# Will this change to a Trainium2 kernel pass its check?

The kernel runs 3 model parts in a row (electra, cnx2, lstm) on the 8 cores of one Trainium2 chip. It is written with Tile and Bass and kept as a source tree under src/, which a build step joins into one file. The check builds it, runs it in the instruction-level simulator with the race detector on, and compares the outputs with a reference. The source before the change passes.

## The change

~~~diff
--- a/src/common/arena.py
+++ b/src/common/arena.py
@@ -21,6 +21,8 @@
             start += nbytes(shape, dtype)
         assert start <= TOTAL, (plan[-1][0], start)
         return start
+    def share(self, name, shape, dtype):
+        self.at[name] = self.nc.dram_tensor(name, list(shape), dtype, addr_space="Shared")
     def __getitem__(self, name):
         return self.at[name]
     def pair_of(self, ap):
--- a/src/common/exchange.py
+++ b/src/common/exchange.py
@@ -10,11 +10,11 @@
         self.sent = Line(env.tc, f"{self.name}_out{len(self.outs) or ''}", env.nc.gpsimd.remote_dma_broadcast_local_sem_inc)
         self.outs.append(self.sent)
         env.transfers.append(self.sent)
-    def send(self, env, dst, src, kind, pattern, **sizes):
+    def send(self, env, dst, src, kind, pattern, shared=False, **sizes):
         if self.renew and self.sent.n:
             self.own(env)
         env.nc.gpsimd.remote_dma_broadcast_einops(dst, src, self.arrived.sem, self.sent.sem, sizes=sizes or None, **{kind: pattern})
-        self.arrived.n += ARRIVED
+        self.arrived.n += ARRIVED * (2 if shared else 1)
         self.sent.n += self.sent.step
         return self.arrived.n
     def close(self, s, dst, src):
--- a/src/common/map.py
+++ b/src/common/map.py
@@ -14,6 +14,7 @@
     work = max(a.stack(bridge, electra.FRONT), a.stack(bridge, electra.BACK), a.stack(state, cnx2.WORK))
     cweights = a.stack(work, cnx2.WEIGHTS)
     assert a.stack(work, lstm.POST) <= cweights
-    end = a.stack(cweights, lstm.RECUR + lstm.STORED)
-    assert end <= TOTAL
+    assert a.stack(cweights, lstm.RECUR) <= TOTAL
+    for t in electra.SHARED + lstm.SHARED:
+        a.share(*t)
 
--- a/src/electra/leave.py
+++ b/src/electra/leave.py
@@ -34,7 +34,7 @@
         i, self.i = self.i, self.i + 1
         a, cols = self.env.arena, slice(128 * i, 128 * i + 128)
         s.need(self.env.nc.gpsimd, "e_y0")
-        self.mail.send(self.env, a["e_y0all"][:, :, cols], a["e_y0"][:, cols], "repeat", "R p f -> S p R f")
+        self.mail.send(self.env, a["e_y0all"][:, :, cols], a["e_y0"][:, cols], "repeat", "R p f -> S p R f", shared=True)
         if i == 3:
             self.mail.close(s, ["e_y0all"], ["e_y0"])
 def store(env):
--- a/src/electra/plan.py
+++ b/src/electra/plan.py
@@ -22,5 +22,6 @@
     ("e_nT", (128, 4, KEEP), BF16), ("e_hid", (128, 16, KEEP), BF16),
 ]
 ROWS = [("e_rows", (1, 6, D), BF16)]
-KEPT = [("e_y0", (KEEP, D), BF16), ("e_y0all", (KEEP, HEADS, D), BF16)]
+KEPT = [("e_y0", (KEEP, D), BF16)]
+SHARED = [("e_y0all", (KEEP, HEADS, D), BF16)]
 
--- a/src/lstm/last.py
+++ b/src/lstm/last.py
@@ -2,12 +2,11 @@
 from concourse.alu_op_type import AluOpType as Op
 from src.common.exchange import Mail
 from src.common.pe import linger, transpose
-from src.lstm.config import SLOTS, UNITS
-from src.lstm.post import HALF, Post
+from src.lstm.config import SLOTS
+from src.lstm.post import Post
 Act = mybir.ActivationFunctionType
-BLOCK = 64
 class Last(Post):
-    banks = {"project": (0, 0), "flip": (0, 1), "up": (0, 0), "turn": ((1, 1), (0, 1), (1, 1)), "down": ((3, 0), (2, 0), (2, 1)), "total": ((3, 1), (0, 0))}
+    banks = {"project": (0, 0), "flip": (0, 1), "up": (0, 0), "turn": ((1, 1), (0, 1), (1, 0)), "down": ((3, 0), (2, 0), (2, 1)), "total": (0, 0)}
     root = "act"
     def __init__(self, *args):
         super().__init__(*args)
@@ -36,6 +35,11 @@
         if end == SLOTS:
             self.note("up", (s.pe, s.pe(mm)))
             s.done(s.pe, s.pe.n, "l_X", "l_wmup")
+    def scale(self):
+        super().scale()
+        a, s, r = self.a, self.s, self.r
+        m = s.dve(self.nc.vector.tensor_scalar_mul(a["l_diag"][0:r, 0:r], a["ident"][0:r, 0:r], a["l_mv"][0:r, self.ring, 2:3]))
+        self.note("diag", (s.dve, m))
     def finish(self):
         a, nc, s, r, i = self.a, self.nc, self.s, self.r, self.ring
         ps, mv = a.banks[self.banks["up"][0]][0:r, self.banks["up"][1], :], a["l_mv"][0:r, i, :]
@@ -43,38 +47,38 @@
         self.need(nc.vector, "up", "scale")
         self.before("turned", nc.vector, 2)
         self.before("hid_read", nc.scalar, 2)
+        self.before("hid_read", nc.vector, 2)
         for e in (nc.scalar, nc.vector):
             self.before("p_sent", e, 2)
-        s.need(nc.vector, "l_sums")
-        z = []
-        for c in cols:
-            zf = s.dve(nc.vector.scalar_tensor_tensor(out=a["l_zf"][0:r, c], in0=a["l_sums"][0:r, c], scalar=mv[:, 0:1], in1=ps[:, c], op0=Op.mult, op1=Op.add))
-            s.dve.hold(nc.vector, zf)
-            z.append(s.dve(nc.vector.tensor_scalar_mul(a["l_z"][0:r, i, c], a["l_zf"][0:r, c], mv[:, 2:3])))
-        s.give(self.banks["up"], s.dve, zf)
-        hid = [self.hidden(m, cols[m], z[m]) for m in range(2)]
+        s.need(nc.vector, "l_sums", "l_bmup")
+        s.need(nc.scalar, "l_bmup")
+        z = [s.dve(nc.vector.scalar_tensor_tensor(out=a["l_z"][0:r, i, c], in0=a["l_sums"][0:r, c], scalar=mv[:, 0:1], in1=ps[:, c], op0=Op.mult, op1=Op.add)) for c in cols]
+        s.give(self.banks["up"], s.dve, z[2])
+        self.need(nc.tensor, "diag")
+        hid = [self.hidden(m, cols[m], z[m]) for m in range(3)]
         self.env.stream.hold(nc.tensor, "l_wmdown")
         banks = [s.take(bank)[0:r, :] for bank in self.banks["down"]]
         for m in range(3):
-            if m == 1:
-                hid.append(self.hidden(2, cols[2], z[2]))
-            s.act.hold(nc.tensor, hid[m])
-            w = a["l_wmdown"][:, m, :].rearrange("p (s n f) -> p n s f", s=8, n=3)
+            hid[m][0].hold(nc.tensor, hid[m][1])
             for n in range(3):
-                mm = nc.tensor.matmul(banks[n].rearrange("p (s f) -> p s f", s=8), lhsT=a["l_hid"][:, i, m, 0:r], rhs=w[:, n], start=m == 0, stop=m == 2)
+                mm = nc.tensor.matmul(banks[n], lhsT=a["l_hid"][:, i, m, 0:r], rhs=a["l_wmdown"][:, m, 512 * n:512 * n + 512], start=m == 0, stop=m == 2)
                 if m == 2:
                     self.leave(n, banks[n], s.pe(mm))
-        s.done(s.pe, s.pe.n, "l_hid", "l_wmdown", "l_z", "ident")
+        s.done(s.pe, s.pe.n, "l_hid", "l_wmdown", "l_z", "l_diag")
         s.done(s.act, s.act.n, "l_hid", "l_bmup", "l_psend")
-        s.done(s.dve, s.dve.n, "l_z", "l_zf", "l_mv", "l_sums", "l_psend")
+        s.done(s.dve, s.dve.n, "l_z", "l_mv", "l_sums", "l_psend", "l_diag", "l_hid")
     def hidden(self, m, cols, z):
         a, nc, s, r, bank = self.a, self.nc, self.s, self.r, self.banks["turn"][m]
-        ps = s.take(bank)[:, 0:r]
+        ps, out, b = s.take(bank)[:, 0:r], a["l_hid"][:, self.ring, m, 0:r], a["l_bmup"][:, m:m + 1]
         s.dve.hold(nc.tensor, z)
-        s.pe.hold(nc.scalar, s.pe(transpose(self.env, ps, a["l_z"][0:r, self.ring, cols], a["ident"][0:r, 0:r])))
-        s.need(nc.scalar, "l_bmup")
-        h = s.act(nc.scalar.activation(a["l_hid"][:, self.ring, m, 0:r], ps, Act.Relu, bias=a["l_bmup"][:, m:m + 1]))
-        s.give(bank, s.act, h)
+        mark = s.pe(transpose(self.env, ps, a["l_z"][0:r, self.ring, cols], a["l_diag"][0:r, 0:r]))
+        if m == 1:
+            s.pe.hold(nc.vector, mark)
+            h = (s.dve, s.dve(nc.vector.tensor_scalar(out=out, in0=ps, scalar1=b, scalar2=0.0, op0=Op.add, op1=Op.max)))
+        else:
+            s.pe.hold(nc.scalar, mark)
+            h = (s.act, s.act(nc.scalar.activation(out, ps, Act.Relu, bias=b)))
+        s.give(bank, *h)
         return h
     def leave(self, n, ps, mark):
         a, nc, s, r = self.a, self.nc, self.s, self.r
@@ -86,25 +90,5 @@
             s.pe.hold(nc.vector, mark)
             line, m = s.dve, s.dve(nc.vector.tensor_copy(out=out, in_=ps))
         s.give(self.banks["down"][n], line, m)
-        line.hold(nc.gpsimd, m)
-        dst = a["l_precv"][0:r, self.g, :, BLOCK * n:BLOCK * n + BLOCK]
-        self.note("precv", (self.p_mail.arrived, self.p_mail.send(self.env, dst, out, "rearrange", "R p (S f) -> S p R f")))
-    def total(self):
-        a, nc, s, g, r = self.a, self.nc, self.s, self.g, self.r
-        linger(self.env, s, (1, 0), (self.p_mail.sent, self.p_mail.sent.n), 1)
-        self.need(nc.tensor, "precv")
-        self.before("o_sent", nc.vector, 2)
-        for h, bank in enumerate(self.banks["total"]):
-            c = slice(HALF * h, HALF * h + HALF)
-            ps = s.take(bank)[0:r, 0:HALF]
-            self.bias(ps, "l_bmd", c)
-            for k in range(8):
-                mm = nc.tensor.matmul(ps, lhsT=a["ident"][0:r, 0:r], rhs=a["l_precv"][0:r, g, k, c], start=False, stop=k == 7)
-            s.pe.hold(nc.vector, s.pe(mm))
-            m = s.dve(nc.vector.tensor_tensor(out=a["l_own"][0:r, self.ring, c], in0=ps, in1=a["l_xo"][0:r, g, c], op=Op.add))
-            s.dve.hold(nc.gpsimd, m)
-            arrived = self.o_mail.send(self.env, a[f"l_out{g}"][0:r, :, c], a["l_own"][0:r, self.ring, c], "repeat", "R p f -> S p R f")
-        s.done(self.o_mail.arrived, arrived, f"l_out{g}")
-        s.done(s.pe, s.pe.n, "l_precv", "ident", "l_bmd", "ones")
-        s.done(s.dve, s.dve.n, "l_own", "l_xo")
+        self.note(f"part{n}_", (line, m))
 
--- a/src/lstm/layer.py
+++ b/src/lstm/layer.py
@@ -11,11 +11,11 @@
 Act = mybir.ActivationFunctionType
 FILL = {
     0: "rows 0, spin 6", 1: "rows 1, spin 6", 2: "rows 2, columns, spin 6", 3: "spin 8", 4: "0.project, spin 2, 0.flip", 5: "bias, gain 0 12, spin 4",
-    6: "sums 0 12", 7: "0.up 0 12", 8: "0.turn, spin 1, 1.project", 9: "1.flip, 0.down 0 1", 10: "0.down 2, spin 4", 11: "1.up 0 6, 2.project 0, spin 4",
+    6: "sums 0 12", 7: "0.up 0 12", 8: "0.turn, spin 1, 1.project", 9: "1.flip, 0.down 0 1", 10: "0.down 2, spin 4", 11: "1.up 0 6, 2.project 0, spin 3",
 }
 LEE = {1: "y0", 2: "y0", 3: "y0", 4: "y0", 5: "0.share_x", 10: "1.share_x", 11: "0.share_parts"}
-TAIL = """2.project 1, 1.up 6 9, 2.flip, 2.share_x, sqrt, 1.up 9 12, 0.total, 0.share_out, spin 2, 1.turn, 1.down 0, 2.up 0 6, 1.down 1, 2.up 6 12,
-    1.down 2, 1.share_parts, 2.finish, 1.total, 1.share_out, 2.total"""
+TAIL = """2.project 1, 1.up 6 9, 2.flip, 2.share_x, sqrt, 1.up 9 12, 0.total, spin 2, 1.turn, 1.down 0 1, 2.up 0 6, 1.down 2, 1.share_parts,
+    0.share_out, 2.up 6 12, 2.finish, 2.share_parts, 1.total, 1.share_out, 2.total, 2.share_out"""
 RESIDUAL = {1: 0, 2: 1, 7: 2}
 STORES = {6: "e_y0all", 7: "l_y1r"}
 class Stages:
--- a/src/lstm/plan.py
+++ b/src/lstm/plan.py
@@ -19,7 +19,7 @@
     ("l_xres", (128, 2, UNITS), F32), ("l_xo", (128, 3, UNITS), F32),
     ("l_st", (128, 2, 6), F32), ("l_stall", (128, 2, 8, 6), F32), ("l_mv", (128, 2, 8), F32),
     ("l_psend", (128, 2, H), BF16), ("l_precv", (128, 3, 8, UNITS), BF16),
-    ("l_own", (128, 2, UNITS), BF16),
+    ("l_own", (128, 2, UNITS), BF16), ("l_diag", (128, 128), BF16),
 ]
-STORED = [(f"l_out{g}", (128, 8, UNITS), BF16) for g in range(3)]
+SHARED = [(f"l_out{g}", (128, 8, UNITS), BF16) for g in range(3)]
 
--- a/src/lstm/post.py
+++ b/src/lstm/post.py
@@ -204,7 +204,7 @@
     def share_out(self):
         r = self.r
         self.need(self.nc.gpsimd, "own")
-        m = self.o_mail.send(self.env, self.a[f"l_out{self.g}"][0:r, :, :], self.a["l_own"][0:r, self.ring, :], "repeat", "R p f -> S p R f")
+        m = self.o_mail.send(self.env, self.a[f"l_out{self.g}"][0:r, :, :], self.a["l_own"][0:r, self.ring, :], "repeat", "R p f -> S p R f", shared=True)
         self.s.done(self.o_mail.arrived, m, f"l_out{self.g}")
         self.note("o_sent", (self.o_mail.sent, self.o_mail.sent.n))
         self.s.done(self.o_mail.sent, self.o_mail.sent.n, "l_own")
~~~

## Review

Nothing has been read yet beyond the diff, which moves e_y0all and l_out0 to l_out2 into shared DRAM tensors and rewrites the last LSTM tile. How does the unchanged src/lstm/last.py order its banks, tiles and sends?

~~~text
$ cat -n src/lstm/last.py | sed -n '1,80p'
1	from concourse import mybir
2	from concourse.alu_op_type import AluOpType as Op
3	from src.common.exchange import Mail
4	from src.common.pe import linger, transpose
5	from src.lstm.config import SLOTS, UNITS
6	from src.lstm.post import HALF, Post
7	Act = mybir.ActivationFunctionType
8	BLOCK = 64
9	class Last(Post):
10	    banks = {"project": (0, 0), "flip": (0, 1), "up": (0, 0), "turn": ((1, 1), (0, 1), (1, 1)), "down": ((3, 0), (2, 0), (2, 1)), "total": ((3, 1), (0, 0))}
11	    root = "act"
12	    def __init__(self, *args):
13	        super().__init__(*args)
14	        self.second = Mail(self.env, "l_x2")
15	    def share_x(self):
16	        a, env, r, i = self.a, self.env, self.r, self.ring
17	        x, xT = self.X(), a["l_xT"][:, i, :, :].rearrange("p h r -> p (h r)")
18	        half = lambda mail, h: mail.send(env, x[:, 6 * h:6 * h + 6, :], xT[:, r * h:r * h + r], "repeat", "R (k q) f -> S (q R) k f", k=6, q=16)
19	        self.need(self.nc.gpsimd, "xT", "st")
20	        half(self.x_mail, 0)
21	        m = self.x_mail.send(env, a["l_stall"][0:r, i, :, :], a["l_st"][0:r, i, :], "repeat", "R p f -> S p R f")
22	        self.note("x", (self.x_mail.arrived, m))
23	        self.note("x_sent", (self.x_mail.sent, self.x_mail.sent.n))
24	        self.note("xb", (self.second.arrived, half(self.second, 1)))
25	    def up(self, first, end):
26	        a, nc, s, bank, x = self.a, self.nc, self.s, self.banks["up"], self.X()
27	        if first == 0:
28	            self.scale()
29	            linger(self.env, s, (1, 0), s.board[f"x_sent{self.g}"][0], 2)
30	        else:
31	            self.need(nc.tensor, "xb")
32	        self.need(nc.tensor, "x")
33	        ps = (s.take(bank) if first == 0 else a.banks[bank[0]][:, bank[1], :])[0:self.r, 0:384]
34	        for k in range(first, end):
35	            mm = nc.tensor.matmul(ps, lhsT=x[:, k, :], rhs=a["l_wmup"][:, k, :], start=k == 0, stop=k == SLOTS - 1)
36	        if end == SLOTS:
37	            self.note("up", (s.pe, s.pe(mm)))
38	            s.done(s.pe, s.pe.n, "l_X", "l_wmup")
39	    def finish(self):
40	        a, nc, s, r, i = self.a, self.nc, self.s, self.r, self.ring
41	        ps, mv = a.banks[self.banks["up"][0]][0:r, self.banks["up"][1], :], a["l_mv"][0:r, i, :]
42	        cols = [slice(128 * m, 128 * m + 128) for m in range(3)]
43	        self.need(nc.vector, "up", "scale")
44	        self.before("turned", nc.vector, 2)
45	        self.before("hid_read", nc.scalar, 2)
46	        for e in (nc.scalar, nc.vector):
47	            self.before("p_sent", e, 2)
48	        s.need(nc.vector, "l_sums")
49	        z = []
50	        for c in cols:
51	            zf = s.dve(nc.vector.scalar_tensor_tensor(out=a["l_zf"][0:r, c], in0=a["l_sums"][0:r, c], scalar=mv[:, 0:1], in1=ps[:, c], op0=Op.mult, op1=Op.add))
52	            s.dve.hold(nc.vector, zf)
53	            z.append(s.dve(nc.vector.tensor_scalar_mul(a["l_z"][0:r, i, c], a["l_zf"][0:r, c], mv[:, 2:3])))
54	        s.give(self.banks["up"], s.dve, zf)
55	        hid = [self.hidden(m, cols[m], z[m]) for m in range(2)]
56	        self.env.stream.hold(nc.tensor, "l_wmdown")
57	        banks = [s.take(bank)[0:r, :] for bank in self.banks["down"]]
58	        for m in range(3):
59	            if m == 1:
60	                hid.append(self.hidden(2, cols[2], z[2]))
61	            s.act.hold(nc.tensor, hid[m])
62	            w = a["l_wmdown"][:, m, :].rearrange("p (s n f) -> p n s f", s=8, n=3)
63	            for n in range(3):
64	                mm = nc.tensor.matmul(banks[n].rearrange("p (s f) -> p s f", s=8), lhsT=a["l_hid"][:, i, m, 0:r], rhs=w[:, n], start=m == 0, stop=m == 2)
65	                if m == 2:
66	                    self.leave(n, banks[n], s.pe(mm))
67	        s.done(s.pe, s.pe.n, "l_hid", "l_wmdown", "l_z", "ident")
68	        s.done(s.act, s.act.n, "l_hid", "l_bmup", "l_psend")
69	        s.done(s.dve, s.dve.n, "l_z", "l_zf", "l_mv", "l_sums", "l_psend")
70	    def hidden(self, m, cols, z):
71	        a, nc, s, r, bank = self.a, self.nc, self.s, self.r, self.banks["turn"][m]
72	        ps = s.take(bank)[:, 0:r]
73	        s.dve.hold(nc.tensor, z)
74	        s.pe.hold(nc.scalar, s.pe(transpose(self.env, ps, a["l_z"][0:r, self.ring, cols], a["ident"][0:r, 0:r])))
75	        s.need(nc.scalar, "l_bmup")
76	        h = s.act(nc.scalar.activation(a["l_hid"][:, self.ring, m, 0:r], ps, Act.Relu, bias=a["l_bmup"][:, m:m + 1]))
77	        s.give(bank, s.act, h)
78	        return h
79	    def leave(self, n, ps, mark):
80	        a, nc, s, r = self.a, self.nc, self.s, self.r
~~~

Nothing has been read yet of the base class Post, which Last extends and whose methods now take over. How does the upper part of src/lstm/post.py define the class and its methods?

~~~text
$ cat -n src/lstm/post.py | sed -n '1,80p'
1	from concourse import bass, mybir
2	from concourse.alu_op_type import AluOpType as Op
3	from src.common import norm
4	from src.common.pe import transpose
5	from src.lstm.config import BATCH, EPS, MID, SLOTS, UNITS, weight_slot
6	Act = mybir.ActivationFunctionType
7	HALF = UNITS // 2
8	RINGS = {"project": (3, 1), "flip": (2, 0), "up": (3, 0), "turn": (2, 1), "down": ((3, 0), (2, 0), (2, 1)), "total": (3, 1)}
9	class Post:
10	    banks, root = RINGS, "pool"
11	    def __init__(self, env, s, g, steps, x_mail, p_mail, o_mail):
12	        self.env, self.s, self.g, self.a, self.nc, self.steps = env, s, g, env.arena, env.nc, steps
13	        self.r, self.ring = BATCH * len(steps), g % 2
14	        self.x_mail, self.p_mail, self.o_mail = x_mail, p_mail, o_mail
15	    def note(self, key, *marks):
16	        self.s.note(f"{key}{self.g}", *marks)
17	    def need(self, engine, *keys):
18	        self.s.need(engine, *(f"{key}{self.g}" for key in keys))
19	    def before(self, key, engine, n=1):
20	        if self.g >= n:
21	            self.s.need(engine, f"{key}{self.g - n}")
22	    def residual(self):
23	        a, g, r, row = self.a, self.g, self.r, BATCH * self.steps[0]
24	        rows = slice(row % 128, row % 128 + r)
25	        src = a["l_y1r"][rows, row // 128, bass.ds(self.env.pid["pool"] % 4 * UNITS, UNITS)]
26	        self.s.need(self.nc.gpsimd, f"l_y1r{row // 128}")
27	        self.before("xo_made", self.nc.gpsimd, 2)
28	        if rows.start:
29	            self.s.pool.hold(self.nc.gpsimd, self.s.pool.n)
30	        self.note("xres", (self.s.pool, self.s.pool(self.nc.gpsimd.tensor_copy(out=a["l_xres"][0:r, self.ring, :], in_=src))))
31	        if rows.start:
32	            self.s.pool.hold(self.nc.gpsimd, self.s.pool.n)
33	        self.s.done(self.s.pool, self.s.pool.n, "l_xres")
34	    def bias(self, ps, name, cols=slice(0, UNITS)):
35	        a = self.a
36	        self.env.stream.hold(self.nc.tensor, name)
37	        self.nc.tensor.matmul(ps, lhsT=a["ones"][0:1, 0:ps.shape[0]], rhs=a[name][:, cols], start=True, stop=False)
38	    def keep(self, step):
39	        a, s, k = self.a, self.s, BATCH * self.steps.index(step)
40	        if k == 0:
41	            self.before("kept_read", self.nc.vector)
42	        m = s.dve(self.nc.vector.tensor_copy(out=a["l_tr"][:, :, k:k + BATCH], in_=a["l_hT"][:, step + 1, :].rearrange("p (c b) -> p c b", b=BATCH)))
43	        self.note("kept", (s.dve, m))
44	        s.done(s.dve, m, "l_tr", "l_hT")
45	    def project(self, part=None):
46	        a, nc, s, g, r = self.a, self.nc, self.s, self.g, self.r
47	        bank, xo = self.banks["project"], a["l_xo"][0:r, g, :]
48	        ps = (a.banks[bank[0]][:, bank[1], :] if part else s.take(bank))[:, 0:UNITS]
49	        if part:
50	            out, h = ps[r - BATCH:r, :], lambda c: a["l_hT"][:, self.steps[-1] + 1, BATCH * c:BATCH * c + BATCH]
51	        else:
52	            n = r if part is None else r - BATCH
53	            out, h = ps[0:n, :], lambda c: a["l_tr"][:, c, 0:n]
54	            self.need(nc.tensor, "kept")
55	        self.env.stream.hold(nc.tensor, "l_wo")
56	        self.bias(out, "l_bo")
57	        for c in range(SLOTS):
58	            mm = nc.tensor.matmul(out, lhsT=h(c), rhs=a["l_wo"][:, weight_slot(c), :], start=False, stop=c == SLOTS - 1)
59	        m = s.pe(mm)
60	        self.note("kept_read", (s.pe, m))
61	        if part == 0:
62	            return
63	        s.pe.hold(nc.vector, m)
64	        self.need(nc.vector, "xres")
65	        self.before("flipped", nc.vector, 2)
66	        self.before("x_sent", nc.vector, 2)
67	        x = [s.dve(nc.vector.tensor_tensor(out=out, in0=ps[0:r, :], in1=a["l_xres"][0:r, self.ring, :], op=Op.add)) for out in (a["l_xs"][0:r, self.ring, :], xo)]
68	        s.give(bank, s.dve, x[1])
69	        self.note("xs", (s.dve, x[0]))
70	        self.note("xo_made", (s.dve, x[1]))
71	        s.dve.hold(nc.vector, x[1])
72	        st = s.dve(nc.vector.bn_stats(out=a["l_st"][0:r, self.ring, :], in_=xo))
73	        self.note("st", (s.dve, st))
74	        s.done(s.pe, m, "l_hT", "l_tr", "l_wo", "l_bo", "ones")
75	        s.done(s.dve, st, "l_xres", "l_xo", "l_st", "l_xs")
76	    def flip(self):
77	        a, nc, s, r = self.a, self.nc, self.s, self.r
78	        ps, xs = s.take(self.banks["flip"]), a["l_xs"][0:r, self.ring, :]
79	        self.need(nc.tensor, "xs")
80	        for h in range(2):
~~~

Nothing has been read yet of the lower part of src/lstm/post.py, where share_out is changed. Which waits and notes stand there?

~~~text
$ cat -n src/lstm/post.py | sed -n '81,160p'
81	            mm = transpose(self.env, ps[0:HALF, r * h:r * h + r], xs[:, HALF * h:HALF * h + HALF], a["ident"][0:r, 0:r])
82	        m = s.pe(mm)
83	        self.note("flipped", (s.pe, m))
84	        s.pe.hold(nc.scalar, m)
85	        self.before("x_sent", nc.scalar, 2)
86	        out = a["l_xT"][:, self.ring, :, :].rearrange("p h r -> p (h r)")[:, 0:2 * r]
87	        c = s.act(nc.scalar.activation(out, ps[0:HALF, 0:2 * r], Act.Copy))
88	        s.give(self.banks["flip"], s.act, c)
89	        self.note("xT", (s.act, c))
90	        s.done(s.pe, m, "l_xs", "ident")
91	        s.done(s.act, c, "l_xT")
92	    def X(self):
93	        return self.a["l_X"][:, self.ring, :, :].rearrange("p s r -> p (s r)")[:, 0:SLOTS * self.r].rearrange("p (s r) -> p s r", s=SLOTS)
94	    def share_x(self):
95	        a, env, nc, mail, r, i = self.a, self.env, self.nc, self.x_mail, self.r, self.ring
96	        self.need(nc.gpsimd, "st")
97	        self.need(nc.gpsimd, "xT")
98	        mail.send(env, a["l_stall"][0:r, i, :, :], a["l_st"][0:r, i, :], "repeat", "R p f -> S p R f")
99	        x, xT = self.X(), a["l_xT"][:, i, :, :].rearrange("p h r -> p (h r)")
100	        for h in range(2):
101	            m = mail.send(env, x[:, 6 * h:6 * h + 6, :], xT[:, r * h:r * h + r], "repeat", "R (k q) f -> S (q R) k f", k=6, q=16)
102	        self.note("x", (mail.arrived, m))
103	        self.note("x_sent", (mail.sent, mail.sent.n))
104	        if self.g:
105	            mail.close(self.s, ["l_X", "l_stall"], ["l_xT", "l_st"])
106	    def scale(self):
107	        a, nc, s, r, i = self.a, self.nc, self.s, self.r, self.ring
108	        self.need(nc.vector, "x")
109	        m = norm.row_scale(self.env, s, a["l_stall"][0:r, i, :, :].rearrange("p r f -> p (r f)"), 8, a["l_mv"][0:r, i, :], EPS, root=self.root)
110	        self.note("scale", (s.dve if self.root == "act" else s.pool, m))
111	        s.done(s.dve, s.dve.n, "l_stall", "l_mv")
112	        s.done(s.pool, s.pool.n, "l_mv", "half")
113	        s.done(s.act, s.act.n, "l_mv")
114	    def up(self, first, end):
115	        a, nc, s, r, i, bank, ks = self.a, self.nc, self.s, self.r, self.ring, self.banks["up"], range(first, end)
116	        if first == 0:
117	            self.scale()
118	        ps = (s.take(bank) if ks[0] == 0 else a.banks[bank[0]][:, bank[1], :])[0:r, 0:MID]
119	        self.need(nc.tensor, "x")
120	        s.need(nc.tensor, "l_wmup")
121	        x = self.X()
122	        for k in ks:
123	            mm = nc.tensor.matmul(ps, lhsT=x[:, k, :], rhs=a["l_wmup"][:, k, :], start=k == 0, stop=k == SLOTS - 1)
124	        if ks[-1] != SLOTS - 1:
125	            return
126	        m = s.pe(mm)
127	        s.pe.hold(nc.vector, m)
128	        self.need(nc.vector, "scale")
129	        s.need(nc.vector, "l_sums")
130	        self.before("turned", nc.vector, 2)
131	        z, mv = a["l_zf"][0:r, :], a["l_mv"][0:r, i, :]
132	        m2 = s.dve(nc.vector.scalar_tensor_tensor(out=z, in0=a["l_sums"][0:r, :], scalar=mv[:, 0:1], in1=ps, op0=Op.mult, op1=Op.add))
133	        s.give(self.banks["up"], s.dve, m2)
134	        s.dve.hold(nc.vector, m2)
135	        z = s.dve(nc.vector.tensor_scalar_mul(a["l_z"][0:r, i, :], z, mv[:, 2:3]))
136	        self.note("z", (s.dve, z))
137	        s.done(s.pe, m, "l_X", "l_wmup")
138	        s.done(s.dve, z, "l_z", "l_zf", "l_mv", "l_sums")
139	    def turn(self):
140	        a, nc, s, r, i = self.a, self.nc, self.s, self.r, self.ring
141	        ps = s.take(self.banks["turn"])[:, 0:3 * r].rearrange("p (m r) -> p m r", m=3)
142	        self.need(nc.tensor, "z")
143	        for m in range(3):
144	            mm = transpose(self.env, ps[:, m, :], a["l_z"][0:r, i, 128 * m:128 * m + 128], a["ident"][0:r, 0:r])
145	        mark = s.pe(mm)
146	        self.note("turned", (s.pe, mark))
147	        s.pe.hold(nc.scalar, mark)
148	        s.need(nc.scalar, "l_bmup")
149	        self.before("hid_read", nc.scalar, 2)
150	        for m in range(3):
151	            h = s.act(nc.scalar.activation(a["l_hid"][:, i, m, 0:r], ps[:, m, :], Act.Relu, bias=a["l_bmup"][:, m:m + 1]))
152	            self.note(f"hid{m}_", (s.act, h))
153	        s.give(self.banks["turn"], s.act, h)
154	        s.done(s.pe, mark, "l_z", "ident")
155	        s.done(s.act, h, "l_hid", "l_bmup")
156	    def down(self, *ns):
157	        a, nc, s, r, i = self.a, self.nc, self.s, self.r, self.ring
158	        self.env.stream.hold(nc.tensor, "l_wmdown")
159	        for e in (nc.scalar, nc.vector):
160	            self.before("p_sent", e, 2)
~~~

Nothing has been read yet of the end of src/lstm/post.py. Which engine sends the parts and the outputs, and what do those sends wait for?

~~~text
$ cat -n src/lstm/post.py | sed -n '161,230p'
161	        for n in ns:
162	            bank = self.banks["down"][n]
163	            ps = s.take(bank)[0:r, :]
164	            for m in range(3):
165	                self.need(nc.tensor, f"hid{m}_")
166	                mm = nc.tensor.matmul(ps, lhsT=a["l_hid"][:, i, m, 0:r], rhs=a["l_wmdown"][:, m, 512 * n:512 * n + 512], start=m == 0, stop=m == 2)
167	            m = s.pe(mm)
168	            out = a["l_psend"][0:r, i, 512 * n:512 * n + 512]
169	            if n:
170	                s.pe.hold(nc.scalar, m)
171	                mark = (s.act, s.act(nc.scalar.activation(out, ps, Act.Copy)))
172	            else:
173	                s.pe.hold(nc.vector, m)
174	                mark = (s.dve, s.dve(nc.vector.tensor_copy(out=out, in_=ps)))
175	            self.note(f"part{n}_", mark)
176	            s.give(bank, *mark)
177	        self.note("hid_read", (s.pe, m))
178	        s.done(s.pe, s.pe.n, "l_hid", "l_wmdown")
179	        s.done(s.act, s.act.n, "l_psend")
180	        s.done(s.dve, s.dve.n, "l_psend")
181	    def share_parts(self):
182	        r = self.r
183	        for n in range(3):
184	            self.need(self.nc.gpsimd, f"part{n}_")
185	        m = self.p_mail.send(self.env, self.a["l_precv"][0:r, self.g, :, :], self.a["l_psend"][0:r, self.ring, :], "rearrange", "R p (S f) -> S p R f")
186	        self.note("precv", (self.p_mail.arrived, m))
187	        self.s.done(self.p_mail.arrived, m, "l_precv")
188	        self.note("p_sent", (self.p_mail.sent, self.p_mail.sent.n))
189	        self.s.done(self.p_mail.sent, self.p_mail.sent.n, "l_psend")
190	    def total(self):
191	        a, nc, s, g, r = self.a, self.nc, self.s, self.g, self.r
192	        ps = s.take(self.banks["total"])[0:r, 0:UNITS]
193	        self.bias(ps, "l_bmd")
194	        self.need(nc.tensor, "precv")
195	        for k in range(8):
196	            mm = nc.tensor.matmul(ps, lhsT=a["ident"][0:r, 0:r], rhs=a["l_precv"][0:r, g, k, :], start=False, stop=k == 7)
197	        m = s.pe(mm)
198	        s.pe.hold(nc.vector, m)
199	        self.before("o_sent", nc.vector, 2)
200	        self.note("own", (s.dve, s.dve(nc.vector.tensor_tensor(out=a["l_own"][0:r, self.ring, :], in0=ps, in1=a["l_xo"][0:r, g, :], op=Op.add))))
201	        s.give(self.banks["total"], s.dve, s.dve.n)
202	        s.done(s.pe, m, "l_precv", "ident", "l_bmd", "ones")
203	        s.done(s.dve, s.dve.n, "l_own", "l_xo")
204	    def share_out(self):
205	        r = self.r
206	        self.need(self.nc.gpsimd, "own")
207	        m = self.o_mail.send(self.env, self.a[f"l_out{self.g}"][0:r, :, :], self.a["l_own"][0:r, self.ring, :], "repeat", "R p f -> S p R f")
208	        self.s.done(self.o_mail.arrived, m, f"l_out{self.g}")
209	        self.note("o_sent", (self.o_mail.sent, self.o_mail.sent.n))
210	        self.s.done(self.o_mail.sent, self.o_mail.sent.n, "l_own")
211	    def store(self):
212	        row = BATCH * self.steps[0]
213	        self.nc.sync.dma_start(out=self.env.outs[2][row:row + self.r, :], in_=self.a[f"l_out{self.g}"][0:self.r, :, :].rearrange("p r f -> p (r f)"))
~~~

Nothing has been read yet of the stage order. What do FILL, LEE and TAIL hold in src/lstm/layer.py, and how does it run LEE and TAIL?

~~~text
$ cat -n src/lstm/layer.py | sed -n '1,80p'
1	from concourse import mybir
2	from src.common import tables
3	from src.common.exchange import Mail
4	from src.common.pe import linger, spin
5	from src.electra import leave
6	from src.lstm import prepare, rows
7	from src.lstm.config import STEPS, TILES
8	from src.lstm.last import Last
9	from src.lstm.post import Post
10	from src.lstm.recur import Recurrence
11	Act = mybir.ActivationFunctionType
12	FILL = {
13	    0: "rows 0, spin 6", 1: "rows 1, spin 6", 2: "rows 2, columns, spin 6", 3: "spin 8", 4: "0.project, spin 2, 0.flip", 5: "bias, gain 0 12, spin 4",
14	    6: "sums 0 12", 7: "0.up 0 12", 8: "0.turn, spin 1, 1.project", 9: "1.flip, 0.down 0 1", 10: "0.down 2, spin 4", 11: "1.up 0 6, 2.project 0, spin 4",
15	}
16	LEE = {1: "y0", 2: "y0", 3: "y0", 4: "y0", 5: "0.share_x", 10: "1.share_x", 11: "0.share_parts"}
17	TAIL = """2.project 1, 1.up 6 9, 2.flip, 2.share_x, sqrt, 1.up 9 12, 0.total, 0.share_out, spin 2, 1.turn, 1.down 0, 2.up 0 6, 1.down 1, 2.up 6 12,
18	    1.down 2, 1.share_parts, 2.finish, 1.total, 1.share_out, 2.total"""
19	RESIDUAL = {1: 0, 2: 1, 7: 2}
20	STORES = {6: "e_y0all", 7: "l_y1r"}
21	class Stages:
22	    def __init__(self, env, s, posts, y0):
23	        self.env, self.s, self.posts, self.share = env, s, posts, y0
24	    def __call__(self, names):
25	        for name, *args in (n.split() for n in names.split(",") if n.strip()):
26	            tile, _, what = name.rpartition(".")
27	            getattr(self.posts[int(tile)] if tile else self, what)(*map(int, args))
28	    def spin(self, n):
29	        spin(self.env, self.s, (1, 0), n)
30	    def rows(self, t):
31	        rows.turn(self.env, self.s, t)
32	    def columns(self):
33	        prepare.mlp_columns(self.env, self.s)
34	    def bias(self):
35	        prepare.mlp_bias(self.env, self.s)
36	    def gain(self, a, b):
37	        prepare.mlp_gain(self.env, self.s, range(a, b))
38	    def sums(self, a, b):
39	        prepare.mlp_sums(self.env, self.s, range(a, b), (2, 1))
40	    def sqrt(self):
41	        tables.warm(self.env, self.s, Act.Sqrt)
42	    def y0(self):
43	        self.share.quarter(self.s)
44	def run(env, s, loads):
45	    mails = {n: Mail(env, f"l_{n}") for n in ("x0", "x1", "p0", "p1", "p2", "o0", "o1", "o2")}
46	    posts = [(Last if g == 2 else Post)(env, s, g, steps, mails[f"x{g % 2}"], mails[f"p{g}"], mails[f"o{g}"]) for g, steps in enumerate(TILES)]
47	    rec, y0 = Recurrence(env, s), leave.Share(env)
48	    stages = Stages(env, s, posts, y0)
49	    tables.warm(env, s, Act.Sigmoid)
50	    rows.gather(env, s)
51	    for i in range(STEPS):
52	        step(env, s, rec, posts, i, stages)
53	        env.stream.issue(s, loads[i] if i < len(loads) else [], gate=(s.dve, rec.copied))
54	        if i in STORES:
55	            s.done(s.dve, rec.copied, STORES[i])
56	    rec.close()
57	    rec.mails[(STEPS - 1) % 2].arrived.hold(env.nc.tensor, rec.arrived[STEPS])
58	    stages(TAIL)
59	    s.settle(env.nc.scalar, *(p.o_mail.arrived for p in posts), y0.mail.arrived)
60	    return posts
61	def step(env, s, rec, posts, i, stages):
62	    nc = env.nc
63	    if i == 0:
64	        env.stream.hold(nc.tensor, "l_bin", "l_wback")
65	        s.need(nc.tensor, "l_start", "l_win")
66	        rec.bias(0)
67	        rec.gates_h(0, stop=False)
68	        s.need(nc.tensor, "y1t_first0")
69	        rec.gates_x(0, range(0, 3))
70	        s.need(nc.tensor, "y1t_first1")
71	        rec.ready = s.pe(rec.gates_x(0, range(3, 6), stop=True))
72	        s.need(nc.tensor, "y1t")
73	    else:
74	        rec.gates_h(i)
75	        for e in (nc.vector, nc.gpsimd):
76	            rec.mails[(i - 1) % 2].arrived.hold(e, rec.arrived[i])
77	        next(p for p in posts if i - 1 in p.steps).keep(i - 1)
78	        stages(LEE.get(i, ""))
79	    rec.cell(i)
80	    if i + 1 < STEPS:
~~~

The diff and the files read showed that Last has its own total and that tile 2's share_parts is absent from TAIL, and that the change makes it use the Post versions. How does src/common/exchange.py count arrivals and close them?

~~~text
$ cat -n src/common/exchange.py | sed -n '1,60p'
1	from src.common.lines import Line
2	ARRIVED = 16
3	class Mail:
4	    def __init__(self, env, name, renew=False):
5	        self.name, self.renew, self.outs = name, renew, []
6	        self.arrived = Line(env.tc, f"{name}_in", ARRIVED, fresh=True)
7	        env.transfers.append(self.arrived)
8	        self.own(env)
9	    def own(self, env):
10	        self.sent = Line(env.tc, f"{self.name}_out{len(self.outs) or ''}", env.nc.gpsimd.remote_dma_broadcast_local_sem_inc)
11	        self.outs.append(self.sent)
12	        env.transfers.append(self.sent)
13	    def send(self, env, dst, src, kind, pattern, **sizes):
14	        if self.renew and self.sent.n:
15	            self.own(env)
16	        env.nc.gpsimd.remote_dma_broadcast_einops(dst, src, self.arrived.sem, self.sent.sem, sizes=sizes or None, **{kind: pattern})
17	        self.arrived.n += ARRIVED
18	        self.sent.n += self.sent.step
19	        return self.arrived.n
20	    def close(self, s, dst, src):
21	        s.done(self.arrived, self.arrived.n, *dst)
22	        for sent in self.outs:
23	            s.done(sent, sent.n, *src)
24	def hello(env, s):
25	    a, mail = env.arena, Mail(env, "hello")
26	    s.need(env.nc.gpsimd, "half")
27	    mail.send(env, a["hello"][:].rearrange("p (r f) -> p r f", f=1), a["half"][0:1, 0:1], "repeat", "R p f -> S p R f")
28	    mail.close(s, ["hello"], ["half"])
~~~

exchange.py imports Line from src/common/lines.py. How do Line, hold, done, need and settle work in lines.py?

~~~text
$ cat -n src/common/lines.py | sed -n '1,80p'
1	from contextlib import contextmanager
2	from src.common.waits import Waits
3	class Line:
4	    def __init__(self, tc, name, step=1, fresh=False):
5	        self.sem, self.step, self.n, self.name = tc.alloc_semaphore(name, fresh=fresh), step, 0, name
6	        self.wait = Waits(self.sem)
7	    def __call__(self, inst):
8	        inst.then_inc(self.sem, self.step)
9	        self.n += self.step
10	        return self.n
11	    def hold(self, engine, mark):
12	        self.wait(engine, mark)
13	class Section:
14	    def __init__(self, env, done):
15	        self.env, self.done_at, self.board, self.credit, self.settled = env, done, {}, {}, set()
16	        self.pe, self.act, self.dve, self.pool = env.lines
17	    def done(self, line, mark, *names):
18	        whole = [self.env.arena[n][:] if isinstance(n, str) else self.env.arena.pair_of(n) for n in names]
19	        self.done_at.setdefault((line.sem, mark), []).extend(whole)
20	    def settle(self, engine, *keep):
21	        last, kept = {}, {line.sem.num for line in (*self.env.lines, *keep)}
22	        for line in self.env.transfers:
23	            if line.n and line.sem.num not in kept:
24	                last[line.sem.num] = (line.sem, line.n)
25	                self.settled.add(line.sem.num)
26	        for sem, mark in self.env.stream.ends():
27	            last[sem.num] = (sem, mark)
28	        for sem, mark in last.values():
29	            engine.wait_ge(sem, mark)
30	        dropped = [self.done_at.pop(key) for key in list(self.done_at) if key[0].num in last]
31	        listed = {t.tensor.name for tensors in self.done_at.values() for t in tensors}
32	        bare = {t.tensor.name: t for tensors in dropped for t in tensors if t.tensor.name not in listed}
33	        self.done_at.setdefault((self.pe.sem, self.pe.n), []).extend(bare.values())
34	    def close_lines(self):
35	        for line in (*self.env.lines, *self.env.transfers):
36	            if line.n and line.sem.num not in self.settled:
37	                self.done_at.setdefault((line.sem, line.n), [])
38	    def note(self, name, *marks):
39	        self.board[name] = marks
40	    def need(self, engine, *names):
41	        for name in names:
42	            for line, mark in self.board[name]:
43	                line.hold(engine, mark)
44	    def meet(self, *engines):
45	        for engine in engines:
46	            for line in self.env.lines:
47	                line.hold(engine, line.n)
48	    def give(self, bank, line, mark):
49	        self.credit[bank] = (line, mark)
50	    def take(self, bank):
51	        if bank in self.credit:
52	            line, mark = self.credit.pop(bank)
53	            line.hold(self.env.nc.tensor, mark)
54	        return self.env.arena.banks[bank[0]][:, bank[1], :]
55	@contextmanager
56	def section(env, name):
57	    done = {}
58	    with env.tc.tile_critical(name=name, done=done):
59	        sec = Section(env, done)
60	        yield sec
61	        sec.close_lines()
~~~

The reads so far did not show norm.row_scale, which Last.scale follows by a read of column 2 of l_mv. On which engine is that column written and does the DVE wait for it?

~~~text
$ cat -n src/common/norm.py | sed -n '1,70p'
1	from concourse import mybir
2	from concourse.alu_op_type import AluOpType as Op
3	Act = mybir.ActivationFunctionType
4	STAT = 6
5	def row_chunk_stats(env, s, stats, i, x):
6	    return s.dve(env.nc.vector.bn_stats(out=stats[:, STAT * i:STAT * i + STAT], in_=x))
7	def row_scale(env, s, stats, chunks, mv, eps, root="act"):
8	    nc, dve = env.nc, s.dve
9	    dve.hold(nc.vector, dve.n)
10	    m = dve(nc.vector.bn_aggr(out=mv[:, 0:2], in_=stats[:, 0:STAT * chunks]))
11	    if root == "act":
12	        dve.hold(nc.scalar, m)
13	        s.need(nc.scalar, "eps5")
14	        m = s.act(nc.scalar.activation(mv[:, 1:2], mv[:, 1:2], Act.Sqrt, bias=env.eps(eps, mv.shape[0])))
15	        s.act.hold(nc.vector, m)
16	        return dve(nc.vector.reciprocal(mv[:, 2:3], mv[:, 1:2]))
17	    dve.hold(nc.vector, m)
18	    m = dve(nc.vector.tensor_scalar(out=mv[:, 1:2], in0=mv[:, 1:2], scalar1=eps, scalar2=None, op0=Op.add))
19	    dve.hold(nc.gpsimd, m)
20	    s.need(nc.gpsimd, "half")
21	    return s.pool(nc.gpsimd.tensor_tensor(out=mv[:, 2:3], in0=mv[:, 1:2], in1=env.arena["half"][0:mv.shape[0], 0:1], op=Op.pow))
22	def row_normal(env, s, out, x, mv):
23	    return s.dve(env.nc.vector.tensor_scalar(out=out, in0=x, scalar1=mv[:, 0:1], scalar2=mv[:, 2:3], op0=Op.subtract, op1=Op.mult))
~~~

norm.py lines 15 to 16 showed a reciprocal on nc.vector writing column 2 of l_mv, which the changed scale reads on nc.vector with no hold. Do the docs require a wait between dependent instructions of one engine, scalar operands included?

~~~text
$ grep -rnE 'same[- ]engine|own (earlier|previous|write)|back-to-back.*(RAW|depend)|scalar operand|in order.*same engine|pipelin.*(race|semaphore)|race detector' docs
(library or docs, not printed)
~~~

The grep pointed to docs/trainium-docs/engines/02-vector-engine.md lines 313 to 354, where line 325 says that the pipeline flush alone does not protect a DVE read of what the preceding DVE op wrote. What does that page say of a scalar operand?

~~~text
$ cat -n docs/trainium-docs/engines/02-vector-engine.md | sed -n '311,358p'
(library or docs, not printed)
~~~

No line read or changed so far shows a hold between the reciprocal and the multiply. How does the Waits object in src/common/waits.py turn hold calls into waits?

~~~text
$ cat -n src/common/waits.py | sed -n '1,40p'
1	class Waits:
2	    def __init__(self, sem):
3	        self.sem, self.passed = sem, {}
4	    def __call__(self, engine, count):
5	        if self.passed.get(engine.engine, 0) < count:
6	            self.passed[engine.engine] = count
7	            engine.wait_ge(self.sem, count)
~~~

Waits emits a wait when it is called with a count above the one already passed on that engine; Line.hold calls it, Section.note and Section.done do not. The count of 32 per shared send stays open. The unwaited read of l_mv column 2 in the changed scale is the weightiest hazard.

## Verdict

1. The change puts e_y0all and l_out0 to l_out2 into Shared DRAM with doubled arrival counts, runs tile 2 through Post.share_parts, total and share_out, and multiplies by a scaled identity, l_diag.
2. Before, Last.finish waited on nc.vector for "scale" (last.py line 43) before reading l_mv column 2 (line 53).
3. Now Last.scale calls super().scale(), whose last vector instruction is the reciprocal that writes column 2 (norm.py line 16, root "act"). The next vector instruction is tensor_scalar_mul, reading column 2 as scalar. Post.scale only notes the mark (post.py line 110) and its done calls emit no wait, since neither note nor done calls Waits. Nothing orders the read after the write. The vector engine's page (line 325) reports a like case, seen on trn2 in the relaxed ordering mode that is its default: a one-column tensor_reduce result, used as per-partition scalar by the directly following DVE op with no semaphore between, was stale. This unwaited read should fire.
4. Closed: hidden's transposes wait for "diag" on nc.tensor, and hid_read0, p_sent0 and o_sent0 are noted earlier, by tile 0's down (FILL), share_parts (LEE) and share_out (TAIL). hid_read0 is also awaited on nc.vector now. Part marks are noted by leave and awaited by share_parts.
5. Closed: bank (1, 0), now turn's third, is also passed to spin (layer.py line 29) and linger (last.py line 29), which write it on the same tensor engine; finish gives (0, 0), the bank named "up", at z[2] before total takes it.
6. Open: 32 increments per shared send, and the paired cores' double writes. Also open: precision of the bfloat16 l_diag.

Forecast: data race.

## The check

~~~text
tile_stack_electra_cnx2_lstm.py: 43 modules, 1856 lines
E   concourse.bass_interp.WorkerRaceCondition: Worker process crashed during simulation: 2 (exit code 1), 3 (exit code 1), 5 (exit code 1), 8 (exit code 1)
E   Worker 2 raised bass_rust.RaceCondition: Single-core race (core 1)
E   READ(timed_kernel/l_mv_220) without proper synchronization with prior op WRITE(timed_kernel/l_mv_220) which is DVE instruction #244, but this READ is only synchronized with DVE instructions through #243.
E   Prior Instruction I-3615 : DVE Reciprocal wait:S[act]>=142 out=[dt.float32@timed_kernel/l_mv_220_set+2:[[16, 128], [1, 1]]] in=[dt.float32@timed_kernel/l_mv_220_set+1:[[16, 128], [1, 1]]]  update:S[dve]++1 layer=timed_kernel
E   Current Instruction I-3616 : DVE TensorScalarPtr out=[dt.bfloat16@timed_kernel/l_diag_224_set:[[128, 128], [1, 128]]] in=[dt.bfloat16@timed_kernel/ident_96_set:[[128, 128], [1, 128]], dt.float32@timed_kernel/l_mv_220_set+2:[[16, 128], [1, 1]]] op0=AluOpType.mult reverse0=False op1=AluOpType.bypass reverse1=False apply_transpose=False is_tensor_scalar_addr=False is_scalar_tensor_tensor=False is_tensor_tensor_scan=False negate_second_output=False  update:S[dve]++1 layer=timed_kernel
E   Prior WRITE AP: PhysicalAccessPattern(ap=[[16, 128], [1, 1]], offset=2, dtype=dt.float32, dynamic_ap_info=None, memref='timed_kernel/l_mv_220', memsetref='timed_kernel/l_mv_220_set', shape_register=None, bass_ap=None)
E   Current READ AP: PhysicalAccessPattern(ap=[[16, 128], [1, 1]], offset=2, dtype=dt.float32, dynamic_ap_info=None, memref='timed_kernel/l_mv_220', memsetref='timed_kernel/l_mv_220_set', shape_register=None, bass_ap=None)
E   Shadow view of prior WRITE:1757
E   Shadow view of current READ:1757
E   Prior Instruction Traceback:
E     File "test_sim_stack_electra_cnx2_lstm.py", line 1161, in test_tile_stack_electra_cnx2_lstm
E       _rtest()
E     File "test_sim_stack_electra_cnx2_lstm.py", line 867, in test_tile_stack_electra_cnx2_lstm
E       _ret = tile_stack_electra_cnx2_lstm_kernel(tc, ins, outs)
E     File "src/main.py:13, in tile_stack_electra_cnx2_lstm_kernel
E       schedule__run(common_env__Env(tc, ins, outs))
E     File "src/schedule.py:38, in schedule__run
E       posts = lstm_layer__run(env, s, [lstm_loads__mlp_small(env) + wo[0:2], wo[2:5], wo[5:8], up[3:5], up[5:8], md[0:2], md[2:4], md[4:6]])
E     File "src/lstm/layer.py:58, in lstm_layer__run
E       stages(lstm_layer__TAIL)
E     File "src/lstm/layer.py:27, in __call__
E       getattr(self.posts[int(tile)] if tile else self, what)(*map(int, args))
E     File "src/lstm/last.py:27, in up
E       self.scale()
E     File "src/lstm/last.py:39, in scale
E       super().scale()
E     File "src/lstm/post.py:109, in scale
E       m = common_norm__row_scale(self.env, s, a["l_stall"][0:r, i, :, :].rearrange("p r f -> p (r f)"), 8, a["l_mv"][0:r, i, :], lstm_config__EPS, root=self.root)
E     File "src/common/norm.py:16, in common_norm__row_scale
E       return dve(nc.vector.reciprocal(mv[:, 2:3], mv[:, 1:2]))
E   Current Instruction Traceback:
E     File "test_sim_stack_electra_cnx2_lstm.py", line 1161, in test_tile_stack_electra_cnx2_lstm
E       _rtest()
E     File "test_sim_stack_electra_cnx2_lstm.py", line 867, in test_tile_stack_electra_cnx2_lstm
E       _ret = tile_stack_electra_cnx2_lstm_kernel(tc, ins, outs)
E     File "src/main.py:13, in tile_stack_electra_cnx2_lstm_kernel
E       schedule__run(common_env__Env(tc, ins, outs))
E     File "src/schedule.py:38, in schedule__run
E       posts = lstm_layer__run(env, s, [lstm_loads__mlp_small(env) + wo[0:2], wo[2:5], wo[5:8], up[3:5], up[5:8], md[0:2], md[2:4], md[4:6]])
E     File "src/lstm/layer.py:58, in lstm_layer__run
...
E     File "src/lstm/last.py:41, in scale
E       m = s.dve(self.nc.vector.tensor_scalar_mul(a["l_diag"][0:r, 0:r], a["ident"][0:r, 0:r], a["l_mv"][0:r, self.ring, 2:3]))
E   caused by RuntimeError: in instruction I-3616: OpDebugInfo(OpDebugInfoData { op_name: None, tensorizer_id: None, filename: Some("tile_stack_electra_cnx2_lstm.py"), lineno: Some(1510), bass_funcname: Some("lstm_last__Last.scale"), kernel_name: Some("test_tile_stack_electra_cnx2_lstm:timed_kernel"), 
E   (The other workers' errors are in this exception's `raised`, and on stderr.)
1 failed
~~~

## Finding the cause

The check reports the race on column 2 of l_mv between the DVE reciprocal and the following DVE multiply. The patch below adds the missing wait between the two. Does the changed kernel then pass, including the shared sends whose counts stayed open?

The message names a READ of l_mv by DVE instruction I-3616, without synchronization with DVE instruction #244, the WRITE by the reciprocal I-3615. The write comes from norm.row_scale (norm.py line 16), called by Post.scale (post.py line 109) with root "act". The read is the tensor_scalar_mul in Last.scale (last.py line 41), which builds l_diag from column 2 of l_mv. Post.scale notes the reciprocal's mark as "scale", but a note emits no wait, and the read follows the write on DVE at once. The read is synchronized with instructions through #243, one short. The change set this off by adding Last.scale. Before it, column 2 was read in finish, after need(nc.vector, "up", "scale") on line 43.

~~~diff
--- a/src/lstm/last.py
+++ b/src/lstm/last.py
@@ -37,6 +37,7 @@
             s.done(s.pe, s.pe.n, "l_X", "l_wmup")
     def scale(self):
         super().scale()
+        self.need(self.nc.vector, "scale")
         a, s, r = self.a, self.s, self.r
         m = s.dve(self.nc.vector.tensor_scalar_mul(a["l_diag"][0:r, 0:r], a["ident"][0:r, 0:r], a["l_mv"][0:r, self.ring, 2:3]))
         self.note("diag", (s.dve, m))
~~~

The DVE waits for the reciprocal's mark before the multiply, so this race should go. The kernel likely passes; the 32 increments per shared send and the paired writes were not settled by lines read and remain the main risk.

~~~text
tile_stack_electra_cnx2_lstm.py: 43 modules, 1857 lines
Relative error of output 0 in the simulator: 4.166e-03
Relative error of output 1 in the simulator: 5.172e-03
Relative error of output 2 in the simulator: 6.201e-03
1 passed
~~~

## Why

In src/lstm/last.py the added Last.scale calls super().scale(), which ends in the DVE reciprocal of src/common/norm.py line 16, writing column 2 of l_mv. The next DVE instruction, the tensor_scalar_mul that builds l_diag, reads that column with no wait between them: Post.scale notes the mark under "scale", and Section.note emits no wait. The first run raised RaceCondition on this pair: the write was #244, the read was synchronized through #243. With need(self.nc.vector, "scale") as the sole edit, the second run passed.

In these runs a mark noted but not yet awaited did not order the DVE read after the DVE write; in the source before the change and in the version that passed, a need on "scale" stands between the reciprocal and the reads of column 2 in Last.

Read before the verdict: src/lstm/last.py:1-80, src/lstm/post.py:1-80, src/lstm/post.py:81-160, src/lstm/post.py:161-230, src/lstm/layer.py:1-80, src/common/exchange.py:1-60, src/common/lines.py:1-80, src/common/norm.py:1-70, docs/trainium-docs/engines/02-vector-engine.md:311-358, src/common/waits.py:1-40.
